# Will this change to a Trainium2 kernel pass its check?

The kernel runs 4 model parts in a row (aimv2, gmlpb, mamba370, rnnt) on the 8 cores of one Trainium2 chip. It is written with Tile and Bass and kept as a source tree under src/, which a build step joins into one file. The check builds it, runs it in the instruction-level simulator with the race detector on, and compares the outputs with a reference. The source before the change passes.

## The change

~~~diff
--- a/src/common/outputs.py
+++ b/src/common/outputs.py
@@ -7,10 +7,10 @@
     exchange.to_first(k, *[(g[:], [(lambda rank, g=g: g[rank], t)]) for g, (_, t) in zip(out, sources)])
     return out
 def gather_halves(k, y3):
-    out = [k.nc.dram_tensor(f"y3_{h}", [CORES, 32, 512], BF16) for h in range(2)]
-    part = lambda g, h, j: (lambda rank: g[rank, :, 128 * j:128 * j + 128], y3[32 * j:32 * j + 32, h, :])
-    exchange.to_first(k, *[(g[:], [part(g, h, j) for j in range(4)]) for h, g in enumerate(out)])
-    return out
+    g = k.nc.dram_tensor("y3_all", [CORES, 2, 32, 512], BF16)
+    part = lambda j: (lambda rank: g[rank, :, :, 128 * j:128 * j + 128].rearrange("h t f -> t h f"), y3[32 * j:32 * j + 32])
+    exchange.to_first(k, (g[:], [part(j) for j in range(4)]))
+    return g
 def _rows(out):
     return out.rearrange("(i c j) f -> c i (j f)", c=CORES, j=SEQ)
 def store(k, out, g, rows):
@@ -24,8 +24,8 @@
     with on_first(k):
         for n in range(2):
             k.nc.sync.dma_start(out=out[768:1280, 512 * n:512 * n + 512].rearrange("(c r) f -> c r f", c=8), in_=g[:, D * n:D * n + D, :])
-def store_halves(k, out, halves):
+def store_halves(k, out, g):
     with on_first(k):
-        for h, g in enumerate(halves):
-            k.nc.sync.dma_start(out=_rows(out[240 * h:240 * h + 240, :]), in_=g[:, 0:30, :].rearrange("c (i j) f -> c i (j f)", j=SEQ))
+        for h in range(2):
+            k.nc.sync.dma_start(out=_rows(out[240 * h:240 * h + 240, :]), in_=g[:, h, 0:30, :].rearrange("c (i j) f -> c i (j f)", j=SEQ))
 
~~~

## Review

The diff merges the two DRAM tensors y3_0 and y3_1 of gather_halves into one tensor y3_all with one exchange.to_first group. Which lines of src/ call gather_halves, store_halves and to_first?

~~~text
$ grep -rnE 'gather_halves|store_halves|to_first|on_first' src
src/schedule.py:47:    outputs.store_halves(k, outs[3], outputs.gather_halves(k, k["y3"]))
src/common/outputs.py:3:def on_first(k):
src/common/outputs.py:7:    exchange.to_first(k, *[(g[:], [(lambda rank, g=g: g[rank], t)]) for g, (_, t) in zip(out, sources)])
src/common/outputs.py:9:def gather_halves(k, y3):
src/common/outputs.py:12:    exchange.to_first(k, *[(g[:], [part(g, h, j) for j in range(4)]) for h, g in enumerate(out)])
src/common/outputs.py:18:    with on_first(k):
src/common/outputs.py:24:    with on_first(k):
src/common/outputs.py:27:def store_halves(k, out, halves):
src/common/outputs.py:28:    with on_first(k):
src/common/exchange.py:13:def to_first(k, *sets):
~~~

The grep showed one caller of gather_halves and store_halves, src/schedule.py line 47, and to_first defined at src/common/exchange.py line 13. How does to_first use the destination g[:] and the parts, and which semaphores does it count?

~~~text
$ cat -n src/common/exchange.py | sed -n '1,70p'
1	from concourse import mybir
2	from concourse.replica_groups import get_cc_xor_peer_info
3	CORES = [list(range(8))]
4	ENGINES = 4 * 16 + 4 * 8
5	def send(k, *moves):
6	    with k.tc.collective(replica_groups=CORES, shared_outs=[m[0] for m in moves], sems=len(moves)) as cc:
7	        for sem, (out, src, pattern) in zip(cc.sems, moves):
8	            pattern, *sizes = pattern.split(";")
9	            how = "rearrange" if "S" in pattern.split("->")[0] else "repeat"
10	            sizes = {name: int(n) for name, n in (s.split("=") for s in sizes)}
11	            count = cc.remote_dma_broadcast_einops(out, src, remote_sem=sem, sizes=sizes or None, **{how: pattern})
12	            cc.wait_inc(sem, count, acquire=[out])
13	def to_first(k, *sets):
14	    with k.tc.collective(replica_groups=CORES, shared_outs=[s[0] for s in sets], sems=len(sets), stream="outputs", alternate_barrier_sems=True) as cc:
15	        for arm in k.tc.SwitchCoreId([mybir.EngineType.Pool], n=128):
16	            rank = arm.logical % 8
17	            peer = get_cc_xor_peer_info(arm.logical, rank, node_id_4=arm.node_id_4)
18	            for sem, (buffer, parts) in zip(cc.sems, sets):
19	                for place, src in parts:
20	                    cc.remote_dma(place(rank), src, remote_sem=sem, pid=peer.peer_pid, routing_id=peer.peer_routing_id, dma_engine_mask=peer.peer_dma_mask)
21	                if rank == 0:
22	                    cc.wait_inc(sem, len(parts) * ENGINES, acquire=[buffer])
~~~

Lines 18 to 22 of src/common/exchange.py send each part with remote_dma and, at rank 0, wait for len(parts) times 96, with one semaphore per set. The hazards are the sem count and the shape of a three-dimensional transposed remote write. Where in lib/ is remote_dma defined?

~~~text
$ grep -rnE 'def (remote_dma|wait_inc|collective|remote_dma_broadcast_einops|_remote_dma|SwitchCoreId)|class .*Collective' lib/concourse
(library or docs, not printed)
~~~

The caller is src/schedule.py line 47, seen in the first grep. What stands around line 47 in the order of the kernel, and which stage sends its outputs before it?

~~~text
$ cat -n src/schedule.py | sed -n '1,60p'
1	from src.aimv2 import loads as aimv2_loads
2	from src.aimv2.attention import attention
3	from src.aimv2.dense import dense
4	from src.common import exchange, outputs
5	from src.common.dims import AB, ABC
6	from src.gmlpb import loads as gmlpb_loads
7	from src.gmlpb.dense_out import dense_out
8	from src.gmlpb.spatial import spatial
9	from src.mamba370 import loads as mamba_loads
10	from src.mamba370.sequence import sequence
11	from src.rnnt.last import last
12	from src.rnnt import loads as rnnt_loads
13	LOADS = [*gmlpb_loads.POSITION, *aimv2_loads.FIRST, *mamba_loads.W_IN, *aimv2_loads.DOWN[0], *gmlpb_loads.W_IN, *gmlpb_loads.W_OUT,
14	         *aimv2_loads.DOWN[1], *mamba_loads.W_OUT[0], *rnnt_loads.GATES, *mamba_loads.W_OUT[1], *rnnt_loads.DENSE]
15	SLOT = [*range(14), 1,
16	        0, 2, 3,
17	        4, 5, 6,
18	        7, 8, 9, 10, 11,
19	        12, 13, 1,
20	        0, 2,
21	        7, 8, 9, 10,
22	        11, 3,
23	        7, 8, 0, 2, 11]
24	def run(k):
25	    outs = k.outs
26	    attention(k)
27	    turn = "R e S t -> S e R t"
28	    exchange.send(k, (k["recv1a"][:], k["send1a"][:], turn), (k["recv1b"][:], k["send1b"][:], turn))
29	    dense(k)
30	    exchange.send(k, (k["recv2"][:], k["gvn"][:].rearrange("p (s f) -> p s f", s=8), "R t S f -> S t R f"))
31	    spatial(k)
32	    exchange.send(k, *[(k[f"recv3_{q}"][:], k[f"send3_{q}"][:], "R f S t -> S f R t") for q in range(2)])
33	    dense_out(k)
34	    exchange.send(k, (k["recv4"][:], k["send4"][:], "R p q l -> S p R q l"))
35	    sequence(k)
36	    exchange.send(k, *[(k[f"recv5_{f}"][:], k[f"send5_{f}"][:], "R p S l -> S p R l") for f in range(2)])
37	    last(k)
38	    arrived = k.nc.gpsimd.tensor_copy(k["ghalf"][0:1, 0:1], k["sq"][0:1, 0, 0, 0:1])
39	    with k.tc.issue_after(arrived.ins):
40	        y1, first = outputs.gather(k, ("y1_all", k["y1"][:]), ("y0_first", k["y0_0"][:]))
41	    y2, = outputs.gather(k, ("y2_all", k["y2"][:]))
42	    rest, = outputs.gather(k, ("y0_rest", k["y0_1"][:]))
43	    outputs.store(k, outs[1], y1, ABC)
44	    outputs.store(k, outs[0], first, ABC)
45	    outputs.store(k, outs[2], y2, AB)
46	    outputs.store_last(k, outs[0], rest)
47	    outputs.store_halves(k, outs[3], outputs.gather_halves(k, k["y3"]))
~~~

src/schedule.py lines 38 to 47 run four output collectives on one stream, with two semaphores, one, one and now one instead of two for y3. The earlier grep pointed to lib/concourse/tile.py line 603 for the collective context. How are semaphores bound to a collective?

~~~text
$ cat -n lib/concourse/tile.py | sed -n '603,682p'
(library or docs, not printed)
~~~

The grep pointed to lib/concourse/tile.py line 1108 for remote_dma of the collective context. What does it do with the destination access pattern and the source, and which checks does it apply to their shapes?

~~~text
$ cat -n lib/concourse/tile.py | sed -n '1100,1175p'
(library or docs, not printed)
~~~

The collective context of lib/concourse/tile.py passes both access patterns unchanged to the Rust remote_dma. Open hazards are a shape refusal, the smaller slot count, byte layout, and a lost wait. Besides the lib/ lines on remote_dma, the y3 source tile still has to be traced. Which lines of src/ allocate, place, write or read y3, and which set the DRAM tensor names or Tile context options?

~~~text
$ grep -rnE 'y3|TileContext|dram_tensor|collective|y3_all' src
src/schedule.py:47:    outputs.store_halves(k, outs[3], outputs.gather_halves(k, k["y3"]))
src/common/outputs.py:6:    out = [k.nc.dram_tensor(name, [CORES, *t.shape], BF16) for name, t in sources]
src/common/outputs.py:9:def gather_halves(k, y3):
src/common/outputs.py:10:    out = [k.nc.dram_tensor(f"y3_{h}", [CORES, 32, 512], BF16) for h in range(2)]
src/common/outputs.py:11:    part = lambda g, h, j: (lambda rank: g[rank, :, 128 * j:128 * j + 128], y3[32 * j:32 * j + 32, h, :])
src/common/exchange.py:6:    with k.tc.collective(replica_groups=CORES, shared_outs=[m[0] for m in moves], sems=len(moves)) as cc:
src/common/exchange.py:14:    with k.tc.collective(replica_groups=CORES, shared_outs=[s[0] for s in sets], sems=len(sets), stream="outputs", alternate_barrier_sems=True) as cc:
src/rnnt/last.py:42:        finished(k, "y3", (k.dve, end))
src/rnnt/mlp.py:98:    return dve(nc.vector.tensor_tensor(k["y3"][:], bank[:, 0:256].rearrange("p (h f) -> p h f", h=2), k["x3"][:], ALU.add))
src/rnnt/plan.py:21:    "y3": (W + 59168, [128, 2, 128], BF16),
~~~

src/rnnt/plan.py line 21 gives y3 as [128, 2, 128] in BF16. The remote_dma wrapper was read in lib/concourse/tile.py lines 1108 to 1139, and the shape rule for hostgen remote transfers is still sought in lib/. Which lines of the simulator or of the bass layer assert on remote_dma access patterns, such as partition counts, free dimensions or equal shapes?

~~~text
$ grep -rnE '(remote_dma|[Hh]ostgen).*(must|only|cannot|assert|raise|refus|limit)' lib/concourse
(library or docs, not printed)
~~~

The last grep pointed to lib/concourse/bass_interp.py line 2361 for the simulator's handling, but no shape limit of remote_dma itself was shown. What does the simulator demand of the two sides?

~~~text
$ cat -n lib/concourse/bass_interp.py | sed -n '2335,2400p'
(library or docs, not printed)
~~~

The simulator's lines collect the memories of both sides and showed no demand on shapes. The two-plane transfer thus stays open, as does slot reuse. For the slot hazard, grep had pointed to lib/concourse/tile.py line 2266. How does collective choose slots when sems falls from two to one?

~~~text
$ cat -n lib/concourse/tile.py | sed -n '2266,2345p'
(library or docs, not printed)
~~~

Lines 2337 to 2345 say that a collective gets its slots from the ring of the context, those that come next, and starts a barrier among its replica groups. The rest of that docstring is needed: which earlier arrivals does the ready signal wait for on reused slots?

~~~text
$ cat -n lib/concourse/tile.py | sed -n '2345,2420p'
(library or docs, not printed)
~~~

Lines 2361 to 2364 of lib/concourse/tile.py ask for one slot per separately awaited set, and the new set has one wait, as each old set had. Layout, count and slot hazards are worked through in the trace; the remote transfer's tolerance of a third dimension was not shown by any line and stays open. Does the changed kernel pass the check?

## Verdict

1. The change replaces two DRAM tensors, two semaphores and eight sends per core with one tensor y3_all, one semaphore and four sends.
2. Layout: y3 is [128, 2, 128] (src/rnnt/plan.py line 21). A source slice is [32, 2, 128] in t, h, f; the destination [2, 32, 128] is permuted to t, h, f. The store reads plane h, tokens 0 to 29. Values match.
3. Count: src/common/exchange.py lines 4 and 20 to 22 announce len(parts) * ENGINES. ENGINES is 4*16 + 4*8 = 96, so four parts give 384, as each old semaphore had. The wait acquires the whole y3_all, so both stores are covered.
4. Slots: lib/concourse/tile.py lines 2337 and 2410 take the next slots of the ring; one slot is a prefix of the former two, and src/schedule.py line 47 is the last collective in run. Among other slots, the ready signal waits for its own to hold all arrivals announced until then, settled ones excepted (lines 611 to 616).
5. Y3 is still written by the same instruction (src/rnnt/mlp.py line 98), and, as no local_sem is passed, a completion semaphore assigned by Tile releases each source (lib/concourse/tile.py lines 1119 to 1123), so that order is unchanged.
6. Open and heaviest: whether the point-to-point trigger accepts three-dimensional sides with unequal runs. The leading dimension of 32 stays divisible by 16 and 8. Acceptance is likely.

Forecast: passes.

## The check

~~~text
tile_stack_aimv2_gmlpb_mamba370_rnnt.py: 50 modules, 1967 lines
Relative error of output 0 in the simulator: 3.386e-03
Relative error of output 1 in the simulator: 5.365e-03
Relative error of output 2 in the simulator: 7.184e-03
Relative error of output 3 in the simulator: 8.459e-03
1 passed
~~~

## What the pass rests on

The run passed with all four outputs within error, so the three-dimensional sides were accepted. The change's safety rests on the wait for 384 increments at src/common/exchange.py line 22. Which lines of lib/ define SemaphoreRace and RaceCondition, and when is each raised?

~~~text
$ grep -rnE 'SemaphoreRace|RaceCondition' lib/concourse
(library or docs, not printed)
~~~

The grep pointed to lib/concourse/race_detector.pyi lines 41, 42 and 141: SemaphoreRace is a subclass of RaceCondition. What do the stub's notes say about waits met by only part of the increments?

~~~text
$ cat -n lib/concourse/race_detector.pyi | sed -n '84,160p'
(library or docs, not printed)
~~~

The lines of lib/concourse/race_detector.pyi describe a message about an arrived delivery, meant for a core that tracks the remote-DMA group, but did not say how a partial count is classed. Every old and new set of one part keeps 96 under this edit, while the y3_all set falls from 384 to 96. Which error does the check report then?

In src/common/exchange.py line 22 rank 0 announces len(parts) * ENGINES arrivals, 4 * 96 = 384 for the y3_all set, before store_halves may read it. All 32 sends raise this one semaphore. With 96 announced, different mixtures of parts and peers can meet the count, so the two stores on the sync queue may start while parts are still arriving. The simulator should end with a semaphore race on core 0; a plain data race on y3_all is the less likely result.

~~~diff
--- a/src/common/exchange.py
+++ b/src/common/exchange.py
@@ -19,5 +19,5 @@
                 for place, src in parts:
                     cc.remote_dma(place(rank), src, remote_sem=sem, pid=peer.peer_pid, routing_id=peer.peer_routing_id, dma_engine_mask=peer.peer_dma_mask)
                 if rank == 0:
-                    cc.wait_inc(sem, len(parts) * ENGINES, acquire=[buffer])
+                    cc.wait_inc(sem, ENGINES, acquire=[buffer])
 
~~~

Semaphore race: the build succeeds, and the race detector likely raises SemaphoreRace on worker 1, for a wait for 96 on the y3_all semaphore that different increments can meet.

~~~text
tile_stack_aimv2_gmlpb_mamba370_rnnt.py: 50 modules, 1967 lines
E   concourse.bass_interp.WorkerRaceCondition: Worker process crashed during simulation: 1 (exit code 1)
E   Worker 1 raised bass_rust.SemaphoreRace: SP (I-8776) waits for semaphore $139 collective_4_88 >= 112, which can be met by core 0 (I-4779) (incremented it to 32), core 0 (I-4780) (incremented it to 48), core 0 (I-4781) (incremented it to 64), core 0 (I-4782) (incremented it to 80), core 1 (I-4784) (incremented it to 96), core 3 (I-4792) (incremented it to 112) and also by core 4 (I-4773) (incremented it to 312), core 5 (I-4777) (incremented it to 320), core 3 (I-4794) (incremented it to 336), core 7 (I-4769) (incremented it to 344), core 4 (I-4774) (incremented it to 352), core 5 (I-4778) (incremented it to 360), core 3 (I-4795) (incremented it to 376), core 2 (I-4791) (incremented it to 392), core 7 (I-4770) (incremented it to 400): on hardware the wait may pass after either.
1 failed
~~~

## Why

In src/common/exchange.py, to_first sends the four parts of y3 into y3_all on one semaphore, and rank 0 announces len(parts) * ENGINES, 4 * 96 = 384, with y3_all in acquire. Each of the two old semaphores also counted four parts. With that count the changed kernel passed. Cutting it to ENGINES left the one-part sets of gather unchanged, and worker 1 raised SemaphoreRace: SP waited for collective_4_88 >= 112, which different increments from several cores could meet. That run bears out the count; no run isolates the permuted layout, the three-dimensional sides or the choice of slot, which the passing run, with output 3 at 8.459e-03, covers only together. In these runs, the y3 gather held where each semaphore's announced count covered all four parts, and failed where it equalled that of one part.

Read before the verdict: src/common/exchange.py:1-70, src/schedule.py:1-60, lib/concourse/tile.py:603-682, lib/concourse/tile.py:1100-1175, lib/concourse/bass_interp.py:2335-2400, lib/concourse/tile.py:2266-2345, lib/concourse/tile.py:2345-2420.
